# Will this change to a Trainium2 kernel pass its check?

The kernel runs 3 model parts in a row (siglip, confl, internlm) on the 8 cores of one Trainium2 chip. It is written with Tile and Bass and kept as a source tree under src/, which a build step joins into one file. The check builds it, runs it in the instruction-level simulator with the race detector on, and compares the outputs with a reference. The source before the change passes.

## The change

~~~diff
--- a/src/internlm/keys.py
+++ b/src/internlm/keys.py
@@ -2,7 +2,7 @@
 GROUP = 8
 def chunk(nc, a, s, stream, c, banks):
     t = nc.tensor
-    t.wait_ge(*stream.at(plan.KEYS + c))
+    t.wait_ge(*stream.at(plan.KEY[c]))
     for i in range(2):
         ps, n = a.b16(banks[i]), 2 * c + i
         if n > 1:
--- a/src/internlm/plan.py
+++ b/src/internlm/plan.py
@@ -1,7 +1,8 @@
 KEYS = 43
-W = KEYS + 8
+W = KEYS + 4
 WO, ICOS, ISIN = range(W + 6, W + 9)
-VALS = (KEYS - 1, W + 9, W + 10, W + 11)
+KEY = (*range(KEYS, KEYS + 4), *range(W + 9, W + 13))
+VALS = (KEYS - 1, *range(W + 13, W + 16))
 KB, VB = 16, 32
 def vectors(vec, ins):
     for t in range(2):
@@ -9,7 +10,7 @@
 def keys(nc, a, stream, ins, chunks):
     src = ins["internlm_k_past"].rearrange("b k s e -> s (b k) e")
     for c in chunks:
-        stream.load(nc.sync, KEYS + c, a["kTc"][:, KB * c : KB * c + KB, :], src[:, KB * c : KB * c + KB, :])
+        stream.load(nc.sync, KEY[c], a["kTc"][:, KB * c : KB * c + KB, :], src[:, KB * c : KB * c + KB, :])
 def values(nc, a, stream, ins, c):
     src = ins["internlm_v_past"].rearrange("b k s e -> s (b k) e")
     stream.load(nc.sync, VALS[c], a[f"v{c}"][:, :, :], src[:, VB * c : VB * c + VB, :])
--- a/src/prologue.py
+++ b/src/prologue.py
@@ -31,17 +31,16 @@
     iplan.values(nc, a, stream, ins, 0)
     nc.sync.wait_ge(s.vec_pe, 3)
     nc.sync.wait_ge(s.up_pe, 1)
-    iplan.keys(nc, a, stream, ins, range(6))
+    iplan.keys(nc, a, stream, ins, range(4))
     nc.sync.wait_ge(s.gat[1], 48)
-    iplan.keys(nc, a, stream, ins, range(6, 8))
     iplan.weights(nc, a, stream, ins)
     iplan.last(nc, a, stream, ins)
+    nc.sync.wait_ge(s.conv, 16)
+    iplan.keys(nc, a, stream, ins, range(4, 8))
     nc.sync.wait_ge(s.dn_pe, 40)
-    nc.sync.wait_ge(s.conv, 16)
-    iplan.values(nc, a, stream, ins, 1)
     nc.sync.wait_ge(s.gat[0], 80)
-    iplan.values(nc, a, stream, ins, 2)
-    iplan.values(nc, a, stream, ins, 3)
+    for c in range(1, 4):
+        iplan.values(nc, a, stream, ins, c)
 def columns(nc, a, s, vt, vc):
     vectors.columns(nc, a, vt, a["rowT"], a.f32(4, 15), (s.vec_in3, 16), s.vec_pe)
     vectors.keep(nc, a.f32(4, 15), a["taps"][:, :], (s.vec_pe, 3), s.vec_dve)
--- a/src/schedule.py
+++ b/src/schedule.py
@@ -88,10 +88,9 @@
     conv.taps(nc, a, s)
     iqkv.fold(nc, a, s, stream, C("ilm_g1"), 1)
     iqkv.angles(nc, a, stream)
-    for c in (3, 4):
-        keys.chunk(nc, a, s, stream, c, (2, 3))
+    keys.chunk(nc, a, s, stream, 3, (2, 3))
     conv.norm(nc, a, s, C1)
-    nc.tensor.wait_ge(s.kt_act, 10)
+    nc.tensor.wait_ge(s.kt_act, 8)
     for j, h in enumerate((1, 0)):
         conv.project(nc, a, s, stream, h, (40 + 4 * j, 30 + 2 * j, 10 + 2 * j), {})
     nc.tensor.wait_ge(s.cv_dve, 4)
@@ -99,7 +98,7 @@
         got(h, 4, 1.0)
         go(h, 4, 3)
         out(h, 4)
-        key(6 - h)
+        key(5 - h)
     up2 = lambda j, h, hooks: ff.up(nc, a, s, stream, h, "f2", 18 + 4 * j, 5, C("b_f2up"), cplan.F2UP, hooks)
     down2 = lambda j, h, hooks, later=None: ff.down(nc, a, s, stream, h, "f2", 18 + 4 * j, (48 + 4 * j, 34 + 4 * j, 14), cplan.F2DOWN, hooks, later)
     up2(0, 1, {})
@@ -118,8 +117,9 @@
     nc.gpsimd.wait_ge(s.gat[1], 96)
     for send in rest:
         send()
+    key(6)
     key(7)
-    warm(nc, a, 7, 0)
+    warm(nc, a, 2, 0)
 def tail(nc, a, s, stream, full):
     got = lambda: chain.collect(nc, a, s, 0, 5, 0.5)
     outputs.send(nc, s, full[1], a["y1_1"][:, :], 1, s.yout1)
@@ -147,7 +147,7 @@
         blocks(nc, a, s, stream, vs, vc, vt, full)
         for sem, n in ((s.gat[1], 96), (s.y_dve, 3), (s.yout0, 16 * 8), (s.il_dve, 1), (s.dn_act, 42), (s.dn_dve, 14), (s.up_act, 26)):
             nc.sync.wait_ge(sem, n)
-        for load in range(iplan.ISIN, iplan.ISIN + 4):
+        for load in (iplan.ISIN, *iplan.VALS):
             nc.sync.wait_ge(*stream.at(load))
         nc.sync.nop().then_inc(s.fin, 1)
     outputs.store(nc.sync, outs[0], full[0])
~~~

## Review

The change moves loads of keys and values on the queue of nc.sync. What does src/prologue.py issue on each engine, in what order and after which waits?

~~~text
$ cat -n src/prologue.py | sed -n '1,75p'
1	from src.common import consts, vectors
2	from src.confl import plan as cplan
3	from src.internlm import plan as iplan
4	from src.siglip import entry, qkv
5	from src.siglip import plan as splan
6	def first(nc, a, s, stream, ins, vs, vc, vt):
7	    splan.vectors(vs, ins)
8	    vectors.load(nc.scalar, vs, a["rowS"], s.vec_in)
9	    splan.load(nc, a, stream, ins)
10	    consts.make(nc, a, s)
11	    nc.sync.wait_ge(*stream.at(splan.WV))
12	    splan.load_rest(nc, a, s, stream, ins)
13	    pid = nc.sync.partition_id()
14	    cplan.load(nc, a, stream, ins, pid)
15	    cplan.vectors(vc, vt, ins, pid)
16	    iplan.vectors(vc, ins)
17	    vectors.load(nc.sync, vt, a["rowT"], s.vec_in3)
18	    vectors.load_columns(nc.sync, vc, a["colC"], s.vec_in2)
19	    nc.tensor.wait_ge(s.con_dve, 1)
20	    ps, loaded = a.f32(7, vs.w), (s.vec_in, 16 * len(vs.loads))
21	    vectors.columns(nc, a, vs, a["rowS"], ps, loaded, s.vec_pe, slice(0, 18))
22	    nc.scalar.wait_ge(s.vec_pe, 1)
23	    nc.scalar.copy(a["biasA"][:, :], ps[:, 0:9])
24	    nc.scalar.copy(a["gainA"][:, :], ps[:, 9:18]).then_inc(s.col_act, 1)
25	    qkv.clear(nc, a, s)
26	    entry.residual_load(nc, a, s, ins, nc.gpsimd.partition_id())
27	    nc.tensor.wait_ge(s.col_act, 1)
28	    vectors.columns(nc, a, vs, a["rowS"], ps, loaded, s.vec_pe, slice(18, None))
29	def later(nc, a, s, stream, ins):
30	    nc.sync.wait_ge(s.v_pe, 4)
31	    iplan.values(nc, a, stream, ins, 0)
32	    nc.sync.wait_ge(s.vec_pe, 3)
33	    nc.sync.wait_ge(s.up_pe, 1)
34	    iplan.keys(nc, a, stream, ins, range(6))
35	    nc.sync.wait_ge(s.gat[1], 48)
36	    iplan.keys(nc, a, stream, ins, range(6, 8))
37	    iplan.weights(nc, a, stream, ins)
38	    iplan.last(nc, a, stream, ins)
39	    nc.sync.wait_ge(s.dn_pe, 40)
40	    nc.sync.wait_ge(s.conv, 16)
41	    iplan.values(nc, a, stream, ins, 1)
42	    nc.sync.wait_ge(s.gat[0], 80)
43	    iplan.values(nc, a, stream, ins, 2)
44	    iplan.values(nc, a, stream, ins, 3)
45	def columns(nc, a, s, vt, vc):
46	    vectors.columns(nc, a, vt, a["rowT"], a.f32(4, 15), (s.vec_in3, 16), s.vec_pe)
47	    vectors.keep(nc, a.f32(4, 15), a["taps"][:, :], (s.vec_pe, 3), s.vec_dve)
48	    vectors.keep(nc, a["colC"][:, 0 : vc.w], a["vecC"][:, 0 : vc.w], (s.vec_in2, 16 * len(vc.loads)), s.vec_dve)
49	    for eng in (nc.scalar, nc.vector):
50	        eng.wait_ge(s.vec_dve, 3)
~~~

The change also moves key chunks in src/schedule.py. What is the order of work and waits in the first part of src/schedule.py?

~~~text
$ cat -n src/schedule.py | sed -n '1,80p'
1	from concourse import mybir
2	from src import prologue
3	from src.common import outputs, own, plan, vectors
4	from src.common.arena import Arena
5	from src.common.sems import Sems
6	from src.common.stream import Stream
7	from src.common.warm import table, warm
8	from src.confl import attn, chain, conv, ff, tables
9	from src.confl import plan as cplan
10	from src.confl import qkv as cqkv
11	from src.internlm import keys, mix, scores, spread
12	from src.internlm import plan as iplan
13	from src.internlm import qkv as iqkv
14	from src.siglip import attn as sattn
15	from src.siglip import chain as schain
16	from src.siglip import ff as sff
17	from src.siglip import start
18	ACT = mybir.ActivationFunctionType
19	BF = mybir.dt.bfloat16
20	TAIL = """junk hI it1 it2 rot vN snew qb qI sT im isum iP iPb idiag iPT hall1 ident ident32 ics iw_qkv kTc xown
21	recv0 sel st mv tot nw tmp0 normO gsum y1_0 y1_1"""
22	LAST = "vN idiag iPT v0 v1 v2 v3 mixI iw_o part0 recv0 perm y1_1 sel y2 y2all"
23	LATER = "y2 y2all mixI y1_0 hI it1 it2 rot vN snew qb qI sT im isum iP iPb idiag iPT".split()
24	def blocks(nc, a, s, stream, vs, vc, vt, full):
25	    S, C = (lambda n: a["vecS"][:, vs.col[n] :]), (lambda n: a["vecC"][:, vc.col[n] :])
26	    C1 = lambda n: C(n)[:, 0:1]
27	    key = lambda c: keys.chunk(nc, a, s, stream, c, (4, 7))
28	    got = lambda h, k, factor: chain.collect(nc, a, s, h, k, factor)
29	    take = lambda h: chain.handover(nc, a, s, h, 1, 288)
30	    go = lambda h, k, n: chain.settle(nc, a, s, h, k, n)
31	    out = lambda h, k: own.launch(nc, a, s, h, k, 256)
32	    def finish():
33	        vectors.keep(nc, a.f32(7, vs.w), a["vecS"][:, 0 : vs.w], (s.vec_pe, 2), s.vec_dve)
34	        for eng in (nc.scalar, nc.vector, nc.tensor):
35	            eng.wait_ge(s.vec_dve, 1)
36	    start.run(nc, a, s, stream, S("b_q"), finish)
37	    sattn.run(nc, a, s, stream)
38	    table(nc, a, ACT.Gelu_apprx_tanh, 0)
39	    schain.collect(nc, a, s, 0)
40	    schain.settle(nc, a, s, 0)
41	    own.launch(nc, a, s, 0, 0, 288)
42	    nc.tensor.wait_ge(s.at_x, 4)
43	    tables.norms(nc, a, s, stream)
44	    nc.vector.wait_ge(s.tab_act, 11)
45	    nc.tensor.wait_ge(s.tab_act, 11)
46	    schain.collect(nc, a, s, 1)
47	    up_bias = a["vecS"][:, vs.col["b_up"] : vs.col["b_up"] + 4], S("b_up_t")
48	    sff.up(nc, a, s, stream, 0, up_bias, {0: lambda: schain.settle(nc, a, s, 1), 1: lambda: own.launch(nc, a, s, 1, 0, 288)})
49	    prologue.columns(nc, a, s, vt, vc)
50	    tables.expand(nc, a, s, stream, a["taps"])
51	    cqkv.clear(nc, a, s)
52	    sff.down(nc, a, s, stream, 0, {})
53	    sff.up(nc, a, s, stream, 1, up_bias, {3: lambda: take(0), 4: lambda: go(0, 1, 0)})
54	    sff.down(nc, a, s, stream, 1, {1: lambda: out(0, 1)})
55	    table(nc, a, ACT.Silu, 1)
56	    tables.turn(nc, a, s)
57	    up1 = lambda h, hooks: ff.up(nc, a, s, stream, h, "f1", 10 + 4 * h, 2, C("b_f1up"), cplan.F1UP, hooks)
58	    down1 = lambda h, hooks: ff.down(nc, a, s, stream, h, "f1", 10 + 4 * h, (24 + 4 * h, 18 + 4 * h, 6), cplan.F1DOWN, hooks)
59	    up1(0, {2: lambda: take(1), 3: lambda: go(1, 1, 0)})
60	    down1(0, {0: lambda: out(1, 1)})
61	    nc.tensor.wait_ge(s.tab_dve, 3)
62	    key(0)
63	    up1(1, {1: lambda: got(0, 2, 0.5), 2: lambda: go(0, 2, 1), 3: lambda: own.launch(nc, a, s, 0, 2, 256, False)})
64	    down1(1, {})
65	    cqkv.project(nc, a, s, stream, 0, 3, (26, 6), C1, {1: lambda: got(1, 2, 0.5), 2: lambda: go(1, 2, 1)})
66	    out(1, 2)
67	    cqkv.rotate(nc, a, s, 0)
68	    cqkv.project(nc, a, s, stream, 1, 3, (26, 6), C1)
69	    table(nc, a, ACT.Exp, 2)
70	    cqkv.rotate(nc, a, s, 1)
71	    for h in range(2):
72	        outputs.send(nc, s, full[0], a[f"y0_{h}"][:, :], h, s.yout0)
73	    attn.run(nc, a, s, stream, 8, 4, (32, 26, 6))
74	    table(nc, a, ACT.Sigmoid, 3)
75	    for h in range(2):
76	        got(h, 3, 1.0)
77	        go(h, 3, 2)
78	        out(h, 3)
79	    key(1)
80	    nc.tensor.wait_ge(s.dn_act, 30)
~~~

src/prologue.py line 34 puts six key chunks on nc.sync behind s.vec_pe and s.up_pe, and src/schedule.py placed key(0) at line 62 and key(1) at line 79. What follows in src/schedule.py?

~~~text
$ cat -n src/schedule.py | sed -n '78,157p'
78	        out(h, 3)
79	    key(1)
80	    nc.tensor.wait_ge(s.dn_act, 30)
81	    nc.tensor.wait_ge(s.dn_dve, 10)
82	    conv.glu(nc, a, s, stream, 0, 4, C1)
83	    key(2)
84	    conv.glu(nc, a, s, stream, 1, 4, C1)
85	    table(nc, a, ACT.Silu, 4)
86	    nc.tensor.wait_ge(s.kt_act, 6)
87	    iqkv.fold(nc, a, s, stream, C("ilm_g0"), 0)
88	    conv.taps(nc, a, s)
89	    iqkv.fold(nc, a, s, stream, C("ilm_g1"), 1)
90	    iqkv.angles(nc, a, stream)
91	    for c in (3, 4):
92	        keys.chunk(nc, a, s, stream, c, (2, 3))
93	    conv.norm(nc, a, s, C1)
94	    nc.tensor.wait_ge(s.kt_act, 10)
95	    for j, h in enumerate((1, 0)):
96	        conv.project(nc, a, s, stream, h, (40 + 4 * j, 30 + 2 * j, 10 + 2 * j), {})
97	    nc.tensor.wait_ge(s.cv_dve, 4)
98	    for h in (1, 0):
99	        got(h, 4, 1.0)
100	        go(h, 4, 3)
101	        out(h, 4)
102	        key(6 - h)
103	    up2 = lambda j, h, hooks: ff.up(nc, a, s, stream, h, "f2", 18 + 4 * j, 5, C("b_f2up"), cplan.F2UP, hooks)
104	    down2 = lambda j, h, hooks, later=None: ff.down(nc, a, s, stream, h, "f2", 18 + 4 * j, (48 + 4 * j, 34 + 4 * j, 14), cplan.F2DOWN, hooks, later)
105	    up2(0, 1, {})
106	    down2(0, 1, {})
107	    up2(1, 0, {3: lambda: got(1, 5, 0.5)})
108	    def last_norm():
109	        own.average(nc, a, s, 1, 5)
110	        chain.final(nc, a, s, 1, 5)
111	        spread.square(nc, a, s)
112	    def last_spread():
113	        spread.average(nc, a, s, 11)
114	        spread.normalize(nc, a, s)
115	    rest = []
116	    down2(1, 0, {0: last_norm, 2: last_spread}, rest)
117	    spread.launch(nc, a, s)
118	    nc.gpsimd.wait_ge(s.gat[1], 96)
119	    for send in rest:
120	        send()
121	    key(7)
122	    warm(nc, a, 7, 0)
123	def tail(nc, a, s, stream, full):
124	    got = lambda: chain.collect(nc, a, s, 0, 5, 0.5)
125	    outputs.send(nc, s, full[1], a["y1_1"][:, :], 1, s.yout1)
126	    iqkv.project(nc, a, s, 6, got)
127	    table(nc, a, ACT.Exp, 5)
128	    own.average(nc, a, s, 0, 5)
129	    iqkv.rotate(nc, a, s)
130	    chain.final(nc, a, s, 0, 5)
131	    nc.gpsimd.wait_ge(s.y_dve, 4)
132	    outputs.send(nc, s, full[1], a["y1_0"][:, :], 0, s.yout1)
133	    scores.cached(nc, a, s)
134	    scores.softmax(nc, a, s)
135	def run(tc, ins, outs):
136	    nc = tc.nc
137	    ins = {n: t[(slice(None),) * len(t.shape)] for n, t in ins.items()}
138	    a = Arena(nc, plan.SLAB)
139	    for table in plan.tables():
140	        a.place(table)
141	    s, stream = Sems(tc), Stream(tc)
142	    vs, vc, vt = vectors.Vectors(), vectors.Columns(), vectors.Vectors()
143	    full = [nc.dram_tensor(f"full{i}", list(o.shape), BF) for i, o in enumerate(outs[0:2])]
144	    with tc.tile_critical(name="blocks", done={(s.fin, 1): a.listed(None, range(8), LATER) + [full[0][:, :]]}):
145	        prologue.first(nc, a, s, stream, ins, vs, vc, vt)
146	        prologue.later(nc, a, s, stream, ins)
147	        blocks(nc, a, s, stream, vs, vc, vt, full)
148	        for sem, n in ((s.gat[1], 96), (s.y_dve, 3), (s.yout0, 16 * 8), (s.il_dve, 1), (s.dn_act, 42), (s.dn_dve, 14), (s.up_act, 26)):
149	            nc.sync.wait_ge(sem, n)
150	        for load in range(iplan.ISIN, iplan.ISIN + 4):
151	            nc.sync.wait_ge(*stream.at(load))
152	        nc.sync.nop().then_inc(s.fin, 1)
153	    outputs.store(nc.sync, outs[0], full[0])
154	    with tc.tile_critical(name="tail", done={(s.fin1, 1): a.listed(TAIL, (0, 1, 2, 3, 4, 5)) + [full[1][:, :]]}):
155	        tail(nc, a, s, stream, full)
156	        for sem, n in ((s.il_dve, 7), (s.yout1, 16 * 8)):
157	            nc.sync.wait_ge(sem, n)
~~~

src/prologue.py hands the stream object to the plan functions that issue loads. How does src/common/stream.py turn a load number into a semaphore and a count?

~~~text
$ cat -n src/common/stream.py | sed -n '1,10p'
1	RING = 16
2	class Stream:
3	    def __init__(self, tc):
4	        self.ring = [tc.alloc_semaphore(f"load{i}") for i in range(RING)]
5	    def at(self, i):
6	        return self.ring[i % RING], 16 * (i // RING + 1)
7	    def load(self, eng, i, out, in_):
8	        if i >= RING:
9	            eng.wait_ge(self.ring[i % RING], 16 * (i // RING))
10	        eng.dma_start(out=out, in_=in_).then_inc(self.ring[i % RING], 16)
~~~

The change edits the wait on the stream in src/internlm/keys.py. Which waits and increments guard the PSUM banks and the copies of a key chunk there?

~~~text
$ cat -n src/internlm/keys.py | sed -n '1,14p'
1	from src.internlm import plan
2	GROUP = 8
3	def chunk(nc, a, s, stream, c, banks):
4	    t = nc.tensor
5	    t.wait_ge(*stream.at(plan.KEYS + c))
6	    for i in range(2):
7	        ps, n = a.b16(banks[i]), 2 * c + i
8	        if n > 1:
9	            t.wait_ge(s.kt_act, n - 1)
10	        for b in range(GROUP):
11	            x = t.transpose(ps[:, b * 128 : b * 128 + 128], a["kTc"][:, GROUP * n + b, :], a["ident"][:, :])
12	        x.then_inc(s.kt_pe, 1)
13	        nc.scalar.wait_ge(s.kt_pe, n + 1)
14	        nc.scalar.copy(a["kTc"][:, GROUP * n : GROUP * n + GROUP, :].rearrange("p b s -> p (b s)"), ps).then_inc(s.kt_act, 1)
~~~

src/common/plan.py is imported by src/schedule.py line 3. Where does it place tensors in memory and how?

~~~text
$ cat -n src/common/plan.py | sed -n '1,57p'
1	from concourse import mybir
2	BF, F = mybir.dt.bfloat16, mybir.dt.float32
3	SLAB = 208896
4	def chain(o, end, *items):
5	    out = {}
6	    for name, dtype, *shape in items:
7	        n = 4 if dtype == F else 2
8	        for s in shape[1:]:
9	            n *= s
10	        out[name] = (o, shape, dtype)
11	        o += -(-n // 32) * 32
12	    assert o <= end, (items[0][0], o, end)
13	    return out
14	def constants():
15	    yield chain(0, 2176, ("ident", BF, 128, 128), ("sel", BF, 128, 2, 32), ("gsum", F, 128, 128), ("selg", BF, 4, 128),
16	                ("perm", BF, 128, 128), ("fold", F, 128, 32), ("ident32", F, 128, 128), ("junk", F, 128, 8))
17	    yield chain(2176, 11072, ("biasA", BF, 128, 9), ("gainA", F, 128, 9), ("colC", BF, 128, 96), ("vecS", F, 128, 64),
18	                ("vecC", F, 128, 96), ("taps", F, 128, 15), ("brow", BF, 4, 8, 288), ("qkvb", F, 128, 6), ("biasL", BF, 128, 4, 256))
19	def owner():
20	    both = lambda name, dtype, n: ((name + "0", dtype, 128, n), (name + "1", dtype, 128, n))
21	    yield chain(11072, 22528, ("xown", F, 128, 2, 288), *both("xn", BF, 288), *both("tmp", F, 288), ("normO", BF, 128, 2, 256),
22	                *both("hsend", BF, 288), ("st", F, 128, 2, 6), ("mv", F, 128, 2, 2), ("tot", F, 128, 2, 4), ("nw", F, 128, 2, 2, 4),
23	                *both("y0_", BF, 288), *both("y1_", BF, 256), ("y2", BF, 128, 256))
24	def exchange():
25	    both = lambda name, *shape: ((name + "0", BF, *shape), (name + "1", BF, *shape))
26	    yield chain(22528, 55296, *both("hall", 128, 8, 288), *both("part", 128, 2, 1152), *both("recv", 128, 2, 1152), *both("hid", 128, 5, 256))
27	    yield chain(22528, 50176, ("h1", BF, 128, 9, 512), ("xnat", BF, 128, 4, 1152), ("xn1_0", BF, 128, 1152), ("xn1_1", BF, 128, 1152),
28	                ("st1", F, 128, 4, 3, 6), ("mv1", F, 128, 4, 2), ("nx1", F, 128, 2, 2), ("nw1", F, 128, 2, 2, 2), ("x64", BF, 64, 1152))
29	    yield chain(50176, 55296, ("y2all", BF, 128, 8, 256))
30	def scratch():
31	    yield chain(55296, 67776, ("qT", BF, 128, 2, 512), ("kT", BF, 128, 2, 512), ("V", BF, 128, 4, 144), ("P", BF, 128, 3, 512),
32	                ("PT", BF, 128, 2, 512), ("mixT", BF, 128, 2, 512), ("sm", F, 128, 4, 4))
33	    yield chain(55296, 67776, ("rowS", BF, 1, 5632))
34	    yield chain(67776, 86272, ("cs", BF, 128, 2, 4, 32), ("cexp", BF, 128, 8, 128), ("cosT", BF, 128, 512), ("sinT", BF, 128, 512),
35	                ("swap", BF, 128, 128), ("diag", BF, 128, 15, 128), ("uT", BF, 128, 526), ("qraw", BF, 128, 512), ("kraw", BF, 128, 512),
36	                ("vraw", BF, 128, 2, 256), ("rt", F, 128, 2, 256), ("sig", F, 128, 2, 256), ("cst", F, 128, 4, 6), ("cmv", F, 128, 4, 2),
37	                ("csq", F, 128, 2, 4), ("ctot", F, 128, 2, 4), ("cstall", F, 128, 8, 8), ("cn", BF, 128, 4, 128))
38	    yield chain(68288, 70336, ("inverse", BF, 128, 3, 128))
39	    yield chain(77536, 86272, ("rowL", BF, 4, 10, 256))
40	    yield chain(67776, 86272, ("hI", BF, 128, 8, 128), ("it1", F, 128, 384), ("it2", F, 128, 384), ("rot", F, 128, 384), ("vN", BF, 128, 128),
41	                ("snew", F, 128, 2), ("qb", BF, 128, 256), ("qI", BF, 128, 128, 2), ("sT", F, 128, 256), ("im", F, 128, 4), ("isum", F, 128, 8),
42	                ("iP", F, 128, 2, 128), ("iPb", BF, 128, 2, 128), ("idiag", BF, 128, 2, 128), ("iPT", BF, 128, 128, 2), ("mixI", BF, 128, 256))
43	def weights():
44	    yield chain(86272, 94464, ("normS", BF, 128, 4, 288), ("normL", BF, 128, 8, 256))
45	    yield chain(94880, 128480, ("sw_qkv", BF, 128, 3, 9, 144), ("sw_o", BF, 128, 2, 1152), ("sw_up", BF, 128, 9, 538), ("sw_down", BF, 128, 5, 1152))
46	    yield chain(94464, 102656, ("v0", BF, 128, 32, 128))
47	    yield chain(102656, 110848, ("iw_o", BF, 128, 2, 2048))
48	    yield chain(112096, 128480, ("v2", BF, 128, 32, 128), ("v3", BF, 128, 32, 128))
49	    yield chain(128480, 175584, ("cw_f1up", BF, 128, 8, 512), ("cw_f1down", BF, 128, 4, 1024), ("cw_qkv", BF, 128, 3, 8, 128), ("cw_o", BF, 128, 1, 1024),
50	                ("cw_pw1", BF, 128, 2, 8, 128), ("cw_pw2", BF, 128, 1, 1024), ("cw_f2up", BF, 128, 8, 512), ("cw_f2down", BF, 128, 4, 1024))
51	    yield chain(128480, 144864, ("iw_qkv", BF, 128, 16, 512))
52	    yield chain(144864, 153056, ("v1", BF, 128, 32, 128))
53	    yield chain(175584, SLAB, ("kTc", BF, 128, 128, 128), ("ics", BF, 128, 3, 64))
54	    yield chain(191968, 208352, ("rowT", BF, 1, 1920), ("sg_qkv", BF, 128, 3, 9, 144))
55	def tables():
56	    for part in (constants, owner, exchange, scratch, weights):
57	        yield from part()
~~~

The queue waits at src/prologue.py lines 35 to 42 use s.gat, s.dn_pe and s.conv, and key chunks are paced by s.kt_act. Where in src/ do s.conv and the key semaphores get waited on and incremented?

~~~text
$ grep -rnE 'kt_act|kt_dve|kt_pe|s\.conv\b|iplan\.|stream\.at|stream\.load' src
src/prologue.py:11:    nc.sync.wait_ge(*stream.at(splan.WV))
src/prologue.py:16:    iplan.vectors(vc, ins)
src/prologue.py:31:    iplan.values(nc, a, stream, ins, 0)
src/prologue.py:34:    iplan.keys(nc, a, stream, ins, range(6))
src/prologue.py:36:    iplan.keys(nc, a, stream, ins, range(6, 8))
src/prologue.py:37:    iplan.weights(nc, a, stream, ins)
src/prologue.py:38:    iplan.last(nc, a, stream, ins)
src/prologue.py:40:    nc.sync.wait_ge(s.conv, 16)
src/prologue.py:41:    iplan.values(nc, a, stream, ins, 1)
src/prologue.py:43:    iplan.values(nc, a, stream, ins, 2)
src/prologue.py:44:    iplan.values(nc, a, stream, ins, 3)
src/schedule.py:86:    nc.tensor.wait_ge(s.kt_act, 6)
src/schedule.py:94:    nc.tensor.wait_ge(s.kt_act, 10)
src/schedule.py:150:        for load in range(iplan.ISIN, iplan.ISIN + 4):
src/schedule.py:151:            nc.sync.wait_ge(*stream.at(load))
src/internlm/mix.py:13:            t.wait_ge(*stream.at(plan.VALS[part]))
src/internlm/mix.py:20:    t.wait_ge(*stream.at(plan.WO))
src/internlm/plan.py:12:        stream.load(nc.sync, KEYS + c, a["kTc"][:, KB * c : KB * c + KB, :], src[:, KB * c : KB * c + KB, :])
src/internlm/plan.py:15:    stream.load(nc.sync, VALS[c], a[f"v{c}"][:, :, :], src[:, VB * c : VB * c + VB, :])
src/internlm/plan.py:22:            stream.load(nc.sync, i, out, w[1024 * t : 1024 * t + 1024, :].rearrange("(p c) n -> p c n", c=8))
src/internlm/plan.py:26:    stream.load(nc.sync, WO, a["iw_o"][:, :, :], ins["internlm_w_o"].rearrange("(g p) n -> p g n", p=128))
src/internlm/plan.py:28:        stream.load(nc.sync, i, a["ics"][:, i - ICOS, :], ins[f"internlm_{n}"].broadcast_to([128, 64]))
src/internlm/scores.py:10:    t.wait_ge(s.kt_act, 16)
src/internlm/qkv.py:11:        v.wait_ge(*stream.at(plan.W + 2 * i + t))
src/internlm/qkv.py:33:    nc.vector.wait_ge(*stream.at(plan.ICOS))
src/internlm/qkv.py:34:    nc.vector.wait_ge(*stream.at(plan.ISIN))
src/internlm/keys.py:5:    t.wait_ge(*stream.at(plan.KEYS + c))
src/internlm/keys.py:9:            t.wait_ge(s.kt_act, n - 1)
src/internlm/keys.py:12:        x.then_inc(s.kt_pe, 1)
src/internlm/keys.py:13:        nc.scalar.wait_ge(s.kt_pe, n + 1)
src/internlm/keys.py:14:        nc.scalar.copy(a["kTc"][:, GROUP * n : GROUP * n + GROUP, :].rearrange("p b s -> p (b s)"), ps).then_inc(s.kt_act, 1)
src/common/sems.py:6:cv_act sent kt_pe kt_act il_pe il_dve il_act il_sq fold_dve il_fold
src/confl/ff.py:7:    mlp.up(nc, a, s, h, n, K, lambda c, m: cols[:, c, m, :], FF, ACT.Silu, lambda m: bias[:, m : m + 1], arrived, stream.at(load), hooks)
src/confl/ff.py:11:    mlp.down(nc, a, s, h, pieces, D, lhs, FF, a[f"cw_{f}down"], ready, stream.at(load), False, hooks, later=later)
src/confl/tables.py:9:        v.wait_ge(*stream.at(plan.COS + i))
src/confl/tables.py:34:    loaded = [stream.at(plan.NORMS + i) for i in range(10)] + [stream.at(i) for i, _ in plan.ROW.values()]
src/confl/attn.py:17:    mlp.down(nc, a, s, h, pieces, D, lhs, [128], a["cw_o"], [(s.at_x, outs + 2 * h + 2)], stream.at(plan.WO), True, {})
src/confl/plan.py:18:    put = lambda i, out, in_: stream.load(nc.sync, i, out, in_)
src/confl/conv.py:16:        t.wait_ge(*stream.at(plan.PW1U + i))
src/confl/conv.py:42:    exchange.gather(nc, s, a["cstall"][:, :, :], mv[:, :, :].rearrange("p t z -> p (t z)"), s.conv)
(55 lines in all)
~~~

The change numbers KEY as 43 to 46 and 56 to 59 and VALS as 42 and 60 to 62, so issue order stays rising. Stream.load makes load i wait for load i minus 16 on the same ring semaphore, so numbering itself stays ordered. Open hazards: the banks of key(6) and key(7), memory under kTc, and queue order before s.conv. Which PSUM banks, waits and increments do mlp.up and mlp.down use for the f2 layers ahead of key(6)?

~~~text
$ cat -n src/common/mlp.py | sed -n '1,48p'
1	from concourse import mybir
2	from src.common import exchange, tokens
3	from src.common.exchange import ARRIVE
4	ACT = mybir.ActivationFunctionType
5	def up(nc, a, s, h, n, K, w, sizes, func, bias, arrived, loaded, hooks):
6	    t, hall, hid = nc.tensor, a[f"hall{h}"], a[f"hid{h}"]
7	    t.wait_ge(s.gat[h], ARRIVE * arrived)
8	    t.wait_ge(*loaded)
9	    for m, rows in enumerate(sizes):
10	        ps = a.f32((n + m) % 2, 256)
11	        if n + m > 1:
12	            t.wait_ge(s.up_act, n + m - 1)
13	        for c in range(K):
14	            i = t.matmul(ps[0:rows, :], w(c, m), tokens.half(hall, c), start=c == 0, stop=c == K - 1)
15	        i.then_inc(s.up_pe, 1)
16	        nc.scalar.wait_ge(s.up_pe, n + m + 1)
17	        nc.scalar.activation(hid[0:rows, m, :], ps[0:rows, :], func, bias=bias(m)[0:rows, 0:1]).then_inc(s.up_act, 1)
18	        hooks.get(m, lambda: None)()
19	def pieces(D):
20	    return [(u, lo, min(512, D - lo)) for u in range(2) for lo in range(0, D, 512)]
21	def down(nc, a, s, h, n, D, lhs, sizes, w, ready, loaded, both, hooks, later=None):
22	    t, part, count = nc.tensor, a[f"part{h}"], len(pieces(D)) // 2
23	    t.wait_ge(*loaded)
24	    t.wait_ge(s.dn_act, n[1])
25	    t.wait_ge(s.dn_dve, n[2])
26	    for q, (u, lo, cols) in enumerate(pieces(D)):
27	        ps, dve = a.f32(2 + q % 2, cols), both and q % 2
28	        if q > 1:
29	            t.wait_ge(*((s.dn_dve, n[2] + q // 2) if dve else (s.dn_act, n[1] + (q // 2 if both else q - 1))))
30	        for m, rows in enumerate(sizes):
31	            if q == 0 or (u == 1 and lo == 0):
32	                t.wait_ge(*ready[m] if q == 0 else ready[-1])
33	            i = t.matmul(ps, lhs(m, u), w[0:rows, m, lo : lo + cols], start=m == 0, stop=m == len(sizes) - 1)
34	        i.then_inc(s.dn_pe, 1)
35	        eng = nc.vector if dve else nc.scalar
36	        eng.wait_ge(s.dn_pe, n[0] + q + 1)
37	        out = part[:, u, lo : lo + cols]
38	        (eng.tensor_copy(out, ps) if dve else eng.copy(out, ps)).then_inc(s.dn_dve if dve else s.dn_act, 1)
39	        hooks.get(q, lambda: None)()
40	        if q % count == count - 1:
41	            u and hooks.get("last", lambda: None)()
42	            copies = n[1] + (q // 2 if both else q) + 1, n[2] + ((q + 1) // 2 if both else 0)
43	            send = lambda u=u, copies=copies: scatter(nc, a, s, h, u, D, copies)
44	            send() if later is None else later.append(send)
45	def scatter(nc, a, s, h, u, D, copies):
46	    nc.gpsimd.wait_ge(s.dn_act, copies[0])
47	    nc.gpsimd.wait_ge(s.dn_dve, copies[1])
48	    exchange.scatter(nc, s, a[f"recv{h}"][:, u : u + 1, 0:D], a[f"part{h}"][:, u : u + 1, 0:D], s.sct[h][u])
~~~

The semaphore s.conv is named in a gather at line 42 of src/confl/conv.py, and the queue of nc.sync now waits for it before key loads 4 to 7. In src/confl/conv.py, which engine issues the gather, after what, and which banks do norm, project and glu use?

~~~text
$ cat -n src/confl/conv.py | sed -n '1,65p'
1	from concourse import mybir
2	from src.common import exchange, mlp, tokens
3	from src.common.exchange import ARRIVE
4	from src.common.rsqrt import rsqrt
5	from src.confl import plan
6	from src.confl.config import D, EPS, K, TAPS
7	ALU = mybir.AluOpType
8	ACT = mybir.ActivationFunctionType
9	AX = mybir.AxisListType
10	GLU = ((0, 1), (2, 3))
11	CV = (4, 7, 0, 1)
12	def glu(nc, a, s, stream, h, arrived, vec):
13	    t, hall, w = nc.tensor, a[f"hall{h}"], a["cw_pw1"]
14	    t.wait_ge(s.gat[h], ARRIVE * arrived)
15	    for i in (1, 0):
16	        t.wait_ge(*stream.at(plan.PW1U + i))
17	        for c in range(K):
18	            x = t.matmul(a.f32(GLU[h][i], 256), w[:, i, c, :], tokens.half(hall, c), start=c == 0, stop=c == K - 1)
19	        x.then_inc(s.glu_pe, 1)
20	    nc.scalar.wait_ge(s.glu_pe, 2 * h + 1)
21	    nc.scalar.activation(a["sig"][:, h, :], a.f32(GLU[h][1], 256), ACT.Sigmoid, bias=vec("b_gate")).then_inc(s.glu_act, 1)
22	    nc.vector.wait_ge(s.glu_act, h + 1)
23	    nc.vector.wait_ge(s.glu_pe, 2 * h + 2)
24	    nc.vector.scalar_tensor_tensor(a["uT"][:, 7 + 256 * h : 263 + 256 * h], a.f32(GLU[h][0], 256), vec("b_u"), a["sig"][:, h, :], ALU.add, ALU.mult).then_inc(s.glu_dve, 1)
25	def taps(nc, a, s):
26	    p, v = nc.tensor, nc.vector
27	    for t in range(4):
28	        p.wait_ge(s.glu_dve, 2 if t else 1)
29	        for j in range(TAPS):
30	            x = p.matmul(a.f32(CV[t], 128), a["uT"][:, t * 128 + j : t * 128 + j + 128], a["diag"][:, j, :], start=j == 0, stop=j == TAPS - 1)
31	        x.then_inc(s.cv_pe, 1)
32	        v.wait_ge(s.cv_pe, t + 1)
33	        v.bn_stats(a["cst"][:, t, :], a.f32(CV[t], 128))
34	        v.drain()
35	        v.bn_aggr(a["cmv"][:, t, :], a["cst"][:, t, :])
36	    mv, sq = a["cmv"], a["csq"][:, 0, :]
37	    v.drain()
38	    v.tensor_tensor(sq, mv[:, :, 0], mv[:, :, 0], ALU.mult)
39	    v.drain()
40	    v.tensor_tensor(mv[:, :, 1], mv[:, :, 1], sq, ALU.add).then_inc(s.cst_dve, 1)
41	    nc.gpsimd.wait_ge(s.cst_dve, 1)
42	    exchange.gather(nc, s, a["cstall"][:, :, :], mv[:, :, :].rearrange("p t z -> p (t z)"), s.conv)
43	def norm(nc, a, s, vec):
44	    v, tot, sq = nc.vector, a["ctot"], a["csq"][:, 0, :]
45	    v.wait_ge(s.conv, ARRIVE)
46	    v.tensor_reduce(tot[:, :, :], a["cstall"][:, :, :].rearrange("p r (t z) -> p z t r", z=2), AX.X, ALU.add)
47	    v.drain()
48	    v.tensor_scalar(tot[:, :, :], tot[:, :, :], 0.125, None, ALU.mult)
49	    v.drain()
50	    v.tensor_tensor(sq, tot[:, 0, :], tot[:, 0, :], ALU.mult)
51	    v.drain()
52	    v.scalar_tensor_tensor(tot[:, 1, :], sq, EPS, tot[:, 1, :], ALU.subtract, ALU.subtract)
53	    rs = rsqrt(v, tot[:, 1, :], a["csq"])
54	    v.drain()
55	    for t in range(4):
56	        h = t // 2
57	        v.tensor_scalar(a["cn"][:, t, :], a.f32(CV[t], 128), tot[:, 0, t : t + 1], rs[:, t : t + 1], ALU.subtract, ALU.mult).then_inc(s.cv_dve, 1)
58	        nc.tensor.wait_ge(s.cv_dve, t + 1)
59	        nc.tensor.transpose(a.b16(5 + h, 256)[:, (t % 2) * 128 : (t % 2) * 128 + 128], a["cn"][:, t, :], a["ident"][:, :]).then_inc(s.cv_tr, 1)
60	        if t % 2:
61	            nc.scalar.wait_ge(s.cv_tr, t + 1)
62	            nc.scalar.activation(a["mixT"][:, 0, h * 256 : h * 256 + 256], a.b16(5 + h, 256), ACT.Silu, bias=vec("b_dw"), scale=vec("g_dw")).then_inc(s.cv_act, 1)
63	def project(nc, a, s, stream, h, pieces, hooks):
64	    lhs = lambda m, u: a["mixT"][:, 0, h * 256 + u * 128 : h * 256 + u * 128 + 128]
65	    mlp.down(nc, a, s, h, pieces, D, lhs, [128], a["cw_pw2"], [(s.cv_act, h + 1)], stream.at(plan.PW2), True, hooks)
~~~

Calls to iqkv.fold and iqkv.angles sit next to key(3), and iqkv.project follows in the tail. Which banks and semaphores does src/internlm/qkv.py use, on which engines?

~~~text
$ cat -n src/internlm/qkv.py | sed -n '1,62p'
1	from concourse import mybir
2	from src.common import tokens
3	from src.common.exchange import ARRIVE
4	from src.internlm import plan
5	from src.internlm.config import K
6	ALU = mybir.AluOpType
7	AX = mybir.AxisListType
8	def fold(nc, a, s, stream, gains, t):
9	    v = nc.vector
10	    for i in range(3):
11	        v.wait_ge(*stream.at(plan.W + 2 * i + t))
12	    for c in range(8):
13	        w = a["iw_qkv"][:, 8 * t + c, :]
14	        x = v.tensor_scalar(w, w, gains[:, c : c + 1], None, ALU.mult)
15	    x.then_inc(s.il_fold, 1)
16	def project(nc, a, s, arrived, hook):
17	    t, v, hI = nc.tensor, nc.vector, a["hI"]
18	    v.wait_ge(s.gat[1], ARRIVE * arrived)
19	    nc.scalar.wait_ge(s.gat[1], ARRIVE * arrived)
20	    for half, eng, sem in ((0, v, s.il_dve), (1, nc.scalar, s.il_act)):
21	        for c in range(4 * half, 4 * half + 4):
22	            out, src = hI[:, c, :].rearrange("p (r i) -> p r i", r=8), tokens.tile(a["hall1"], c, 1)
23	            x = eng.copy(out, src) if half else eng.tensor_copy(out, src)
24	        x.then_inc(sem, 1)
25	    t.wait_ge(s.il_dve, 2)
26	    t.wait_ge(s.il_act, 1)
27	    t.wait_ge(s.il_fold, 2)
28	    for c in range(K):
29	        x = t.matmul(a.f32(0), hI[:, c % 8, :], a["iw_qkv"][:, c, :], start=c == 0, stop=c == K - 1)
30	        c == 11 and hook()
31	    x.then_inc(s.il_pe, 1)
32	def angles(nc, a, stream):
33	    nc.vector.wait_ge(*stream.at(plan.ICOS))
34	    nc.vector.wait_ge(*stream.at(plan.ISIN))
35	    nc.vector.tensor_scalar(a["ics"][:, 2, :], a["ics"][:, 1, :], -1.0, None, ALU.mult)
36	def rotate(nc, a, s):
37	    t, v, ps = nc.tensor, nc.vector, a.f32(0)
38	    v.wait_ge(s.il_pe, 2)
39	    qk = ps[:, 0:384].rearrange("p (n z e) -> p n z e", n=3, z=2)
40	    cos = a["ics"][:, 0, :].unsqueeze(1).broadcast_to([128, 6, 64])
41	    t1, t2 = a["it1"], a["it2"]
42	    v.tensor_tensor(t1[:, :].rearrange("p (n e) -> p n e", n=6), ps[:, 0:384].rearrange("p (n e) -> p n e", n=6), cos, ALU.mult)
43	    for z in range(2):
44	        sin = a["ics"][:, 2 - z, :].unsqueeze(1).broadcast_to([128, 3, 64])
45	        v.tensor_tensor(t2[:, :].rearrange("p (n z e) -> p n z e", n=3, z=2)[:, :, z, :], qk[:, :, 1 - z, :], sin, ALU.mult)
46	    v.drain()
47	    v.tensor_tensor(a["qb"][:, :], t1[:, 0:256], t2[:, 0:256], ALU.add).then_inc(s.il_dve, 1)
48	    t.wait_ge(s.il_dve, 3)
49	    pt = a.b16(1, 256)
50	    for g in range(2):
51	        x = t.transpose(pt[:, g * 128 : g * 128 + 128], a["qb"][:, g * 128 : g * 128 + 128], a["ident"][:, :])
52	    x.then_inc(s.il_pe, 1)
53	    v.tensor_tensor(a["rot"][:, 256:384], t1[:, 256:384], t2[:, 256:384], ALU.add)
54	    v.tensor_copy(a["vN"][:, :], ps[:, 384:512])
55	    v.wait_ge(s.il_pe, 3)
56	    v.tensor_copy(a["qI"][:, :, :], pt.rearrange("p (g b) -> p b g", g=2)).then_inc(s.il_dve, 1)
57	    v.drain()
58	    k = a["rot"][:, 256:384].unsqueeze(1).broadcast_to([128, 2, 128])
59	    prod = t1[:, 0:256].rearrange("p (g e) -> p g e", g=2)
60	    v.tensor_tensor(prod, a["qb"][:, :].rearrange("p (g e) -> p g e", g=2), k, ALU.mult)
61	    v.drain()
62	    v.tensor_reduce(a["snew"][:, :], prod, AX.X, ALU.add)
~~~

src/confl/conv.py lines 41 and 42 showed the gather for s.conv behind s.cst_dve on nc.gpsimd, with no key(4) ahead of it, and norm has read banks 4 and 7 of the conv taps at s.cv_dve 1 and 2. Ring partners of the new load numbers remain open. Which load numbers does src/confl/plan.py assign, and on which engine are they issued?

~~~text
$ cat -n src/confl/plan.py | sed -n '1,38p'
1	from concourse import bass
2	(F1UP, F1DOWN, WQ, WK, WV, WO, COS, SIN, B_F1, B_O, PW1U, PW1G, PW2, B_PW2, F2UP, F2DOWN, B_F2, NORMS) = range(15, 33)
3	ROW = {"b_f1down": (B_F1, 4), "b_o": (B_O, 5), "b_pw2": (B_PW2, 6), "b_f2down": (B_F2, 7)}
4	NORM = ("f1", "a", "c", "f2", "out")
5	def vectors(vec, row, ins, pid):
6	    g = lambda n: ins[f"confl_{n}"]
7	    for n in ("b_f1up", "b_f2up"):
8	        vec.add(n, g(n), 4)
9	    for n in ("b_q", "b_k", "b_v", "g_dw", "b_dw"):
10	        vec.add(n, g(n))
11	    for i, n in enumerate(("b_u", "b_gate")):
12	        vec.add(n, g("b_pw1")[bass.ds(pid * 128 + 1024 * i, 128)])
13	    row.add("taps", g("taps").rearrange("j c -> (j c)"), 1, 15)
14	def rows(w, k):
15	    return w.rearrange("(p c) n -> p c n", c=k)
16	def load(nc, a, stream, ins, pid):
17	    g = lambda n: ins[f"confl_{n}"]
18	    put = lambda i, out, in_: stream.load(nc.sync, i, out, in_)
19	    row = lambda n: put(ROW[n][0], a["brow"][:, ROW[n][1], 0:256], g(n).rearrange("(g w) -> g w", g=4))
20	    put(F1UP, a["cw_f1up"][:, :, :], rows(g("w_f1up"), 8))
21	    put(F1DOWN, a["cw_f1down"][:, :, :], rows(g("w_f1down"), 4))
22	    for i, n in enumerate("qkv"):
23	        put(WQ + i, a["cw_qkv"][:, i, :, :], rows(g(f"w_{n}"), 8))
24	    put(WO, a["cw_o"][:, :, :], rows(g("w_o"), 1))
25	    for i, n in enumerate(("cos", "sin")):
26	        put(COS + i, a["cs"][:, i, :, :], g(n).rearrange("(p t) e -> p t e", t=4))
27	    row("b_f1down")
28	    row("b_o")
29	    for i in range(2):
30	        put(PW1U + i, a["cw_pw1"][:, i, :, :], rows(g("w_pw1"), 8)[:, :, bass.ds(pid * 128 + 1024 * i, 128)])
31	    put(PW2, a["cw_pw2"][:, :, :], rows(g("w_pw2"), 1))
32	    row("b_pw2")
33	    put(F2UP, a["cw_f2up"][:, :, :], rows(g("w_f2up"), 8))
34	    put(F2DOWN, a["cw_f2down"][:, :, :], rows(g("w_f2down"), 4))
35	    row("b_f2down")
36	    for i, n in enumerate(NORM):
37	        for j in range(2):
38	            put(NORMS + 2 * i + j, a["rowL"][:, 2 * i + j, :], g(("g_", "b_")[j] + n).rearrange("(g w) -> g w", g=4))
~~~

src/confl/plan.py gives PW2 load 27, F2UP 29 and F2DOWN 30, so PW2 shares ring 11 with loads 43 and 59. At the end of blocks the changed nc.sync list waits for load 42 at ring 10 with count 48, while load 58 on that ring is now a key load. The key loads 4 to 7 now leave later, and src/common/plan.py lays rowT and sg_qkv over bytes from 191968, where kTc chunk 4 begins. Which lines of src/ use kTc, rowT, sg_qkv, v1, cw_qkv, cw_o, iw_qkv or iw_o?

~~~text
$ grep -rnE 'kTc|rowT|sg_qkv|iw_qkv|iw_o|cw_qkv|cw_o|cw_f1|"v1"|f"v\{|ics' src
src/prologue.py:17:    vectors.load(nc.sync, vt, a["rowT"], s.vec_in3)
src/prologue.py:46:    vectors.columns(nc, a, vt, a["rowT"], a.f32(4, 15), (s.vec_in3, 16), s.vec_pe)
src/schedule.py:20:TAIL = """junk hI it1 it2 rot vN snew qb qI sT im isum iP iPb idiag iPT hall1 ident ident32 ics iw_qkv kTc xown
src/schedule.py:22:LAST = "vN idiag iPT v0 v1 v2 v3 mixI iw_o part0 recv0 perm y1_1 sel y2 y2all"
src/internlm/mix.py:14:        x = t.matmul(out[:, b, :], a[f"v{part}"][:, c, :], a["iPT"][:, b, :], start=False, stop=b == B - 1, skip_group_check=True)
src/internlm/mix.py:24:            x = t.matmul(a.f32(bank), a["mixI"][:, g * 128 : g * 128 + 128], a["iw_o"][:, g, n * 512 : n * 512 + 512], start=g == 0, stop=g == 1)
src/internlm/plan.py:12:        stream.load(nc.sync, KEYS + c, a["kTc"][:, KB * c : KB * c + KB, :], src[:, KB * c : KB * c + KB, :])
src/internlm/plan.py:15:    stream.load(nc.sync, VALS[c], a[f"v{c}"][:, :, :], src[:, VB * c : VB * c + VB, :])
src/internlm/plan.py:21:            out = a["iw_qkv"][:, 8 * t : 8 * t + 8, lo : lo + w.shape[1]]
src/internlm/plan.py:26:    stream.load(nc.sync, WO, a["iw_o"][:, :, :], ins["internlm_w_o"].rearrange("(g p) n -> p g n", p=128))
src/internlm/plan.py:28:        stream.load(nc.sync, i, a["ics"][:, i - ICOS, :], ins[f"internlm_{n}"].broadcast_to([128, 64]))
src/internlm/scores.py:12:        x = t.matmul(out[:, b, :], a["kTc"][:, b, :], a["qI"][:, b, :], start=b == 0, stop=b == B - 1, skip_group_check=True)
src/internlm/qkv.py:13:        w = a["iw_qkv"][:, 8 * t + c, :]
src/internlm/qkv.py:29:        x = t.matmul(a.f32(0), hI[:, c % 8, :], a["iw_qkv"][:, c, :], start=c == 0, stop=c == K - 1)
src/internlm/qkv.py:35:    nc.vector.tensor_scalar(a["ics"][:, 2, :], a["ics"][:, 1, :], -1.0, None, ALU.mult)
src/internlm/qkv.py:40:    cos = a["ics"][:, 0, :].unsqueeze(1).broadcast_to([128, 6, 64])
src/internlm/qkv.py:44:        sin = a["ics"][:, 2 - z, :].unsqueeze(1).broadcast_to([128, 3, 64])
src/internlm/keys.py:11:            x = t.transpose(ps[:, b * 128 : b * 128 + 128], a["kTc"][:, GROUP * n + b, :], a["ident"][:, :])
src/internlm/keys.py:14:        nc.scalar.copy(a["kTc"][:, GROUP * n : GROUP * n + GROUP, :].rearrange("p b s -> p (b s)"), ps).then_inc(s.kt_act, 1)
src/common/plan.py:47:    yield chain(102656, 110848, ("iw_o", BF, 128, 2, 2048))
src/common/plan.py:49:    yield chain(128480, 175584, ("cw_f1up", BF, 128, 8, 512), ("cw_f1down", BF, 128, 4, 1024), ("cw_qkv", BF, 128, 3, 8, 128), ("cw_o", BF, 128, 1, 1024),
src/common/plan.py:51:    yield chain(128480, 144864, ("iw_qkv", BF, 128, 16, 512))
src/common/plan.py:52:    yield chain(144864, 153056, ("v1", BF, 128, 32, 128))
src/common/plan.py:53:    yield chain(175584, SLAB, ("kTc", BF, 128, 128, 128), ("ics", BF, 128, 3, 64))
src/common/plan.py:54:    yield chain(191968, 208352, ("rowT", BF, 1, 1920), ("sg_qkv", BF, 128, 3, 9, 144))
src/confl/attn.py:17:    mlp.down(nc, a, s, h, pieces, D, lhs, [128], a["cw_o"], [(s.at_x, outs + 2 * h + 2)], stream.at(plan.WO), True, {})
src/confl/plan.py:20:    put(F1UP, a["cw_f1up"][:, :, :], rows(g("w_f1up"), 8))
src/confl/plan.py:21:    put(F1DOWN, a["cw_f1down"][:, :, :], rows(g("w_f1down"), 4))
src/confl/plan.py:23:        put(WQ + i, a["cw_qkv"][:, i, :, :], rows(g(f"w_{n}"), 8))
src/confl/plan.py:24:    put(WO, a["cw_o"][:, :, :], rows(g("w_o"), 1))
src/confl/qkv.py:10:    t, v, hall, w = nc.tensor, nc.vector, a[f"hall{h}"], a["cw_qkv"]
src/siglip/start.py:5:            entry.statistics(nc, a, 2 * pair + j, stream.at(plan.X0 + 2 * pair + j))
src/siglip/qkv.py:26:    nc.vector.tensor_tensor(a["sg_qkv"][:, i, :, :], a["sw_qkv"][:, i, :, :], gain, ALU.mult).then_inc(s.fold_w, 1)
src/siglip/qkv.py:31:        x = nc.scalar.activation(a["sg_qkv"][:, 1, c, :], a["sw_qkv"][:, 1, c, :], ACT.Copy, scale=a["gainA"][:, c : c + 1])
src/siglip/qkv.py:37:    t, h1, w = nc.tensor, a["h1"], a["sg_qkv"]
src/siglip/qkv.py:62:    t, h1, w = nc.tensor, a["h1"], a["sg_qkv"]
src/siglip/entry.py:6:def statistics(nc, a, t, loaded):
~~~

Does the check pass?

## Verdict

1. The change moves key loads 4 to 7 behind s.conv and renumbers loads: KEY 43-46 and 56-59, weights 47-52, WO, ICOS, ISIN 53-55, values 42 and 60-62. Issue order still rises, so each ring wait in src/common/stream.py line 9 names an earlier load.
2. Deadlock: fold needs loads 47-52 and angles 54 and 55, which src/prologue.py issues before the s.conv wait. The gather at src/confl/conv.py line 42 ends taps; of the key chunks only key(3), load 46, lies between taps and norm, beside the second fold and angles. key(4) comes after norm, so no cycle appears.
3. Bytes: kTc chunk 4 starts at 175584 + 4 x 4096 = 191968, over rowT and sg_qkv, but these loads still come after the s.vec_pe and s.up_pe waits, and all four now come after s.gat[1] 48, which loads 4 and 5 gain. v1 keeps dn_pe 40 and s.conv, and gains gat[0] 80.
4. PSUM: after key(3) the PE waits kt_act 8 before project uses banks 2 and 3. key(4) follows cv_dve 4, past the counts 1 and 2 at which norm has read banks 4 and 7. key(6) waits kt_act 11 and 12, the copies of key(5).
5. Heaviest risk: PW2 (27) is waited at 32 while load 59 may increment ring 11, and nc.sync waits load 42 at 48 while 58 may be in flight. The PE passed 48 at key(0), and nc.sync passed 48 issuing 58. The detector's rule is not shown, so this stays only likely harmless; F2UP against v2 had this form before.

Forecast: passes.

## The check

~~~text
tile_stack_siglip_confl_internlm.py: 41 modules, 1417 lines
Relative error of output 0 in the simulator: 3.649e-03
Relative error of output 1 in the simulator: 4.975e-03
Relative error of output 2 in the simulator: 6.440e-03
1 passed
~~~

## What the pass rests on

The check printed 1 passed with relative errors from 3.649e-03 to 6.440e-03, so the kernel passes. In src/prologue.py the change keeps weights and last ahead of the s.conv wait. Does the kernel stop when that wait is put ahead of both?

On nc.vector, fold (src/schedule.py line 87) waits for weight loads before the bn_stats of taps (line 88), and the gather that raises s.conv needs s.cst_dve from the end of taps. With the s.conv wait ahead of the weights, nc.sync waits for the gather, the gather for nc.vector, and nc.vector for a load that nc.sync has not issued, so the kernel should deadlock.

~~~diff
--- a/src/prologue.py
+++ b/src/prologue.py
@@ -33,9 +33,9 @@
     nc.sync.wait_ge(s.up_pe, 1)
     iplan.keys(nc, a, stream, ins, range(4))
     nc.sync.wait_ge(s.gat[1], 48)
+    nc.sync.wait_ge(s.conv, 16)
     iplan.weights(nc, a, stream, ins)
     iplan.last(nc, a, stream, ins)
-    nc.sync.wait_ge(s.conv, 16)
     iplan.keys(nc, a, stream, ins, range(4, 8))
     nc.sync.wait_ge(s.dn_pe, 40)
     nc.sync.wait_ge(s.gat[0], 80)
~~~

The run in the simulator will likely deadlock, with nc.sync waiting for conv at 16 and nc.vector waiting for the ring semaphore load15 at 48, which load 47 would raise.

~~~text
tile_stack_siglip_confl_internlm.py: 41 modules, 1417 lines
E   concourse.bass_interp.DeadlockException: Deadlock detected!
Core 3 deadlocked waiting for Sem177 (conv), sem=0 is_ge 16 in I-387
Core 3 deadlocked waiting for Sem137 (cst_dve), sem=0 is_ge 1 in I-2658
Core 3 deadlocked waiting for Sem197 (load15), sem=32 is_ge 48 in I-2564
Core 3 deadlocked waiting for Sem150 (cv_dve), sem=0 is_ge 1 in I-2721
Core 3 deadlocked waiting for Sem151 (cv_tr), sem=0 is_ge 2 in I-2726
(cores stuck: [0, 1, 2, 3, 4, 5, 6, 7]; every core's waits and its program are in check.log)
1 failed
~~~

## Why

In src/prologue.py the changed nc.sync queue issues iplan.weights and iplan.last before its wait for s.conv at 16; key loads 4 to 7 come after it. In src/schedule.py the first fold, whose nc.vector waits need weight loads, stands before conv.taps, at whose end nc.vector raises s.cst_dve, and the gather that raises s.conv waits for that. With the s.conv wait put ahead of weights and last, the run deadlocked: conv stood at 0 of 16, cst_dve at 0 of 1, and load15, the semaphore of weight load 47, at 32 of 48. The runs do not separate weights from last.

The source before the change and the changed version, which issue the weight loads ahead of the s.conv wait on nc.sync, passed; the version with that wait first deadlocked.

Read before the verdict: src/prologue.py:1-75, src/schedule.py:1-80, src/schedule.py:78-157, src/common/stream.py:1-10, src/internlm/keys.py:1-14, src/common/plan.py:1-57, src/common/mlp.py:1-48, src/confl/conv.py:1-65, src/internlm/qkv.py:1-62, src/confl/plan.py:1-38.
